# Will this change to a Trainium2 kernel pass its check?

The kernel runs 3 model parts in a row (persimmon, moonl, qwen317) on the 8 cores of one Trainium2 chip. It is written with Tile and Bass and kept as a source tree under src/, which a build step joins into one file. The check builds it, runs it in the instruction-level simulator with the race detector on, and compares the outputs with a reference. The source before the change passes.

## The change

~~~diff
--- a/src/common/places.py
+++ b/src/common/places.py
@@ -44,14 +44,15 @@
     "m_qT": (2, A + 10), "m_rot": (1.5, A + 12), "m_t1": (3, A + 13.5), "m_t2": (3, W + 121.5), "m_rotT": (1, W + 124.5),
     "m_qL": (5.75, A + 32), "m_p": (1.25, A + 56, A + 57.25, A + 58.5), "m_pT": (2, A + 18, A + 20), "m_mixL": (5.75, A + 24),
     "m_mixT": (2, A + 30), "m_one": (1 / 32, *(A + 55 + i / 32 for i in range(16))), "m_sq": (1, A + 38),
-    "m_x3": (6, A + 32), "m_h3": (2, A), "m_sqT": (2, A + 2), "m_x3_hi": (2, A + 4), "m_x3_lo": (2, A + 6), "m_root": (0.5, A + 8), "m_h3_all": (7.5, W + 88.5, W + 91, W + 96),
+    "m_x3": (6, A + 32), "m_h3": (2, A), "m_sqT": (2, A + 2), "m_x3_hi": (2, A + 4), "m_x3_lo": (2, A + 6), "m_root": (0.5, A + 8), "m_h3_all": (3.75, *(W + 88.5 + 3.75 * b for b in range(4))), "m_root_all": (2.5, W + 103.5),
+    "m_root_halves": (0.3125, A + 9.03125), "m_root_col": (1 / 32, A + 15.25),
     "m_hid": (5, A + 44), "m_hid_last": (0.125, A + 15), "m_th": (1.25, A + 10, A + 11.25), "m_gate": (1.25, A + 12.5, A + 13.75),
     "m_part": (3, W + 103.5, W + 88.5, A + 55, A + 58, W + 91.5), "m_arrived": (3, A, A + 3, A + 6, A + 16, A + 19), "m_y1": (3, W + 116),
 }
 QWEN = {
     "k_past": (4, A + 10, W + 106.5, W + 84, W + 110.5), "v_past": (16, W),
     "q_kT": (8, W + 16, A + 24), "q_w_qkv": (16, W + 60), "q_w_o": (8, W + 76),
-    "q_x_own": (0.75, A + 9.25), "q_mine": (1 / 32, A + 9), "q_xT_own": (0.375, W + 119), "q_xT": _const(4000, 3072), "q_yT": (0.375, W + 119.5),
+    "q_x_own": (0.75, A + 9.25), "q_mine": (1 / 32, A + 9), "q_over": (0.0625, A + 15.3125, A + 15.375), "q_eps_rows": (0.5, A + 13.9375), "q_eps": (1 / 32, A + 15.28125), "q_xT_own": (0.375, W + 119), "q_xT": _const(4000, 3072), "q_yT": (0.375, W + 119.5),
     "q_sqT": (3, W + 121), "q_h": (1, W + 31), "q_halves": (1, W + 32), "q_part": (1, W + 35), "q_arrived": (4, A + 39), "q_y2": (1, W + 44), "q_one": (0.125, W + 45),
     "q_qk": (1, W + 45.125), "q_u": (1, W + 46.125), "q_t": (1, W + 28), "q_sq2": (1, W + 29), "q_qkv": (0.75, W + 30),
     "q_qm": (1, A + 10), "q_p": (1, A + 11), "q_pT": (1, A + 12), "q_dot": (0.5, A + 13), "q_fresh": (0.0625, A + 13.5),
--- a/src/moonl/down.py
+++ b/src/moonl/down.py
@@ -42,6 +42,6 @@
     def add():
         for a, y in enumerate(ys):
             cols = slice(512 * a, 512 * a + 512)
-            ctx.nc.vector.tensor_tensor(plan.y[lo:hi, cols], y[lo:hi, :], plan.x3[lo:hi, cols], ALU.add)
+            ctx.nc.vector.scalar_tensor_tensor(plan.y[lo:hi, cols], y[lo:hi, :], plan.root_col[lo:hi, :], plan.x3[lo:hi, cols], ALU.mult, ALU.add)
     return add
 
--- a/src/moonl/oproj.py
+++ b/src/moonl/oproj.py
@@ -1,8 +1,7 @@
 from src.common import norms
-from src.common.exchange import gather_chunks
-from src.common.types import ACT, ALU, BF, ENGINES, F32, P
+from src.common.exchange import Exchange
+from src.common.types import ACT, ALU, BF, CORES, ENGINES, F32, P
 from src.moonl import config as c
-CHUNKS = (2, 4, 6)
 STEP = 3
 def blocks(ctx, plan, b):
     nc, n, y = ctx.nc, c.MY_TOKENS, ctx.mem.bank("m_x3T", [P, STEP, c.MY_TOKENS], F32, 4 + b)
@@ -17,33 +16,35 @@
     nc, n, count = ctx.nc, c.MY_TOKENS, c.KT // STEP
     own, sq = ctx.tile("m_h3", [P, c.KT, n], BF), ctx.tile("m_sqT", [P, c.KT, n], BF)
     plan.x3_hi, plan.x3_lo = ctx.tile("m_x3_hi", [P, c.KT, n], BF), ctx.tile("m_x3_lo", [P, c.KT, n], BF)
-    total, root = ctx.mem.bank("m_ss", [P, n], F32, 1), ctx.tile("m_root", [P, n], F32)
-    gain = lambda m: ctx.const.col("moonl_g_m", m)
+    total, plan.root = ctx.mem.bank("m_ss", [P, n], F32, 1), ctx.tile("m_root", [P, n], F32)
+    chunks = [ctx.tile("m_h3_all", [P, CORES, STEP * n], BF) for _ in range(count)]
+    plan.root_all = ctx.tile("m_root_all", [P, CORES, n], F32)
     def add_squares(b):
         for m in range(STEP * b, STEP * b + STEP):
             nc.tensor.matmul(total[:], ctx.const.ones[:], sq[:, m, :], start=m == 0, stop=m == c.KT - 1)
-    def halve(b, y):
-        part = slice(STEP * b, STEP * b + STEP)
-        nc.vector.tensor_copy(plan.x3_hi[:, part, :], y[:])
-        nc.vector.tensor_tensor(plan.x3_lo[:, part, :], y[:], plan.x3_hi[:, part, :], ALU.subtract)
-    with ctx.tc.manual_schedule(engines=ENGINES):
-        for b in range(count):
-            y = blocks(ctx, plan, b)
-            nc.scalar.activation(sq[:, STEP * b : STEP * b + STEP, :], y[:], ACT.Square)
+    with Exchange(ctx, [tile[:] for tile in [*chunks, plan.root_all]], "m_norm") as ex, ctx.tc.manual_schedule(engines=ENGINES):
+        for b, chunk in enumerate(chunks):
+            y, part = blocks(ctx, plan, b), slice(STEP * b, STEP * b + STEP)
+            for a in range(STEP):
+                nc.scalar.mul(own[:, STEP * b + a, :], y[:, a, :], ctx.const.col("moonl_g_m", STEP * b + a))
+            nc.scalar.activation(sq[:, part, :], y[:], ACT.Square)
+            ex.gather(chunk[:], own[:, part, :].rearrange("p k t -> p (k t)"))
             if b:
                 add_squares(b - 1)
-            if b < count - 1:
-                for a in range(STEP):
-                    nc.scalar.mul(own[:, STEP * b + a, :], y[:, a, :], gain(STEP * b + a))
-                halve(b, y)
+            nc.vector.tensor_copy(plan.x3_hi[:, part, :], y[:])
+            nc.vector.tensor_tensor(plan.x3_lo[:, part, :], y[:], plan.x3_hi[:, part, :], ALU.subtract)
         add_squares(count - 1)
-        norms.inverse_root(ctx, root[:], total[:], c.EPS, 1.0 / c.WIDTH)
-        for lo, hi in ((0, 2), (2, 6), (6, c.KT - STEP)):
-            nc.vector.tensor_tensor(own[:, lo:hi, :], own[:, lo:hi, :], root[:].unsqueeze(1).broadcast_to([P, hi - lo, n]), ALU.mult)
-        for a in range(STEP):
-            nc.vector.scalar_tensor_tensor(own[:, c.KT - STEP + a, :], y[:, a, :], gain(c.KT - STEP + a), root[:], ALU.mult, ALU.mult)
-        halve(count - 1, y)
-        plan.hg, plan.hg_arrived = gather_chunks(ctx, "m_norm", "m_h3_all", own[:].rearrange("p k t -> p (k t)"), n, CHUNKS)
+        norms.inverse_root(ctx, plan.root[:], total[:], c.EPS, 1.0 / c.WIDTH)
+        plan.hg = [(STEP * b, STEP * b + STEP, chunk) for b, chunk in enumerate(chunks)]
+        plan.hg_arrived = ex.gather(plan.root_all[:], plan.root[:])
+def root_column(ctx, plan):
+    nc, n, turned = ctx.nc, c.MY_TOKENS, ctx.mem.bank("m_root", [c.MY_TOKENS, 1], F32, 1)
+    halves, plan.root_col = ctx.tile("m_root_halves", [1, 2, n], BF), ctx.tile("m_root_col", [n, 1], F32)
+    nc.vector.tensor_copy(halves[:, 0, :], plan.root[0:1, :])
+    nc.vector.tensor_tensor(halves[:, 1, :], plan.root[0:1, :], halves[:, 0, :], ALU.subtract)
+    for k in range(2):
+        nc.tensor.matmul(turned[:], halves[:, k, :], ctx.const.ones[0:1, 0:1], start=k == 0, stop=k == 1)
+    nc.vector.tensor_copy(plan.root_col[:], turned[:])
 class Residual:
     def __init__(self, ctx, plan):
         self.ctx, self.plan, n = ctx, plan, c.MY_TOKENS
--- a/src/moonl/up.py
+++ b/src/moonl/up.py
@@ -32,16 +32,17 @@
                 if residual and lo == 0:
                     residual = residual.add(s)
         s.finish([plan.w_gu, *(h for _, _, h in plan.hg)], "full")
-        s.finish([plan.hid, *banks, *ths, *gates], "dve")
+        s.finish([plan.hid, plan.root_all, *banks, *ths, *gates], "dve")
         s.finish([plan.hid_last], "last")
 def _finish(ctx, plan, s, m, half, part, y, full, ths, gates):
     nc, pair = ctx.nc, s.count["dve"]
     th, gate = ths[pair % SLOTS], gates[pair % SLOTS]
     if part == 0:
-        s.wait("act", "full", full)
+        s.wait("dve", "full", full)
+        s.wait("act", "mid", s.add("mid", nc.vector.tensor_tensor(gate[:], y[:], plan.root_all[:, 4 * half : 4 * half + 4, :], ALU.mult)))
         s.wait("act", "dve", pair - SLOTS + 1)
-        s.wait("dve", "act", s.add("act", nc.scalar.activation(th[:], y[:], ACT.Tanh, scale=0.5)))
-        s.add("mid", nc.vector.scalar_tensor_tensor(gate[:], th[:], 1.0, y[:], ALU.add, ALU.mult))
+        s.wait("dve", "act", s.add("act", nc.scalar.activation(th[:], gate[:], ACT.Tanh, scale=0.5)))
+        s.add("mid", nc.vector.scalar_tensor_tensor(gate[:], th[:], 1.0, gate[:], ALU.add, ALU.mult))
         return
     out = plan.hid[:, m, :, 4 * half : 4 * half + 4, :].rearrange("p i r j -> p r i j")
     g4, u4 = (t.rearrange("p r (i j) -> p r i j", j=OWN) for t in (gate[:], y[:]))
--- a/src/qwen317/take.py
+++ b/src/qwen317/take.py
@@ -4,13 +4,16 @@
 from src.qwen317 import config as c
 OWN = slice(64, 80)
 BLOCKS = c.BEFORE // 128
-def prepare(ctx, plan, hi, lo):
+def prepare(ctx, plan, hi, lo, root):
     nc, mine = ctx.nc, ctx.mem.bank("q_mine", [P, 1], F32, 1)
     nc.tensor.matmul(mine[:], ctx.const.ones[OWN, :], plan.source[OWN, 16:17], start=True, stop=True)
     factor, plan.residual = ctx.tile("q_mine", [P, 1], F32), ctx.tile("q_x_own", [P, BLOCKS, c.BATCH], F32)
     nc.vector.tensor_copy(factor[:], mine[:])
     nc.vector.tensor_tensor(plan.residual[:], hi[:, :, OWN], lo[:, :, OWN], ALU.add)
-    nc.vector.tensor_scalar_mul(plan.residual[:], plan.residual[:], factor[:])
+    over = ctx.tile("q_over", [P, c.BATCH], F32)
+    nc.vector.reciprocal(over[:], root[:, OWN])
+    nc.vector.scalar_tensor_tensor(plan.residual[:], plan.residual[:], factor[:], over[:].unsqueeze(1).broadcast_to([P, BLOCKS, c.BATCH]),
+                                   ALU.mult, ALU.mult)
 def part(ctx, plan, hid, w_down):
     nc = ctx.nc
     ps, count = Banks(ctx, "q_part", [1]).next([P, BLOCKS, c.BATCH], F32), hid.shape[1]
@@ -37,12 +40,25 @@
     nc.vector.tensor_copy(y[:], ps[:])
     nc.scalar.activation(plan.squares[:].rearrange("p k (r b) -> p k r b", b=c.BATCH),
                          y[:].unsqueeze(2).broadcast_to([P, BLOCKS, times, c.BATCH]), ACT.Square)
+def epsilon(ctx, plan, root_all):
+    nc, over, times = ctx.nc, ctx.tile("q_over", [P, c.BATCH], F32), c.ROWS // c.BATCH
+    rows, column = ctx.tile("q_eps_rows", [1, 2, c.ROWS], BF), ctx.mem.bank("q_eps", [c.ROWS, 1], F32, 1)
+    plan.eps = ctx.tile("q_eps", [c.ROWS, 1], F32)
+    nc.vector.tensor_tensor(over[:], root_all[:, c.SOURCE, OWN], root_all[:, c.SOURCE, OWN], ALU.mult)
+    nc.vector.reciprocal(over[:], over[:])
+    by_row = lambda tile: tile.rearrange("p (r b) -> p r b", b=c.BATCH)
+    wide = over[0:1, :].unsqueeze(1).broadcast_to([1, times, c.BATCH])
+    nc.vector.tensor_copy(by_row(rows[:, 0, :]), wide)
+    nc.vector.tensor_tensor(by_row(rows[:, 1, :]), wide, by_row(rows[:, 0, :]), ALU.subtract)
+    for k in range(2):
+        nc.tensor.matmul(column[:], rows[:, k, :], ctx.const.ones[0:1, 0:1], start=k == 0, stop=k == 1)
+    nc.vector.tensor_scalar_mul(plan.eps[:], column[:], c.EPS)
 def norm(ctx, plan):
     nc, sums = ctx.nc, Banks(ctx, "q_ss", [1]).next([c.ROWS, 1], F32)
     one = plan.one = ctx.tile("q_one", [c.ROWS, 32], F32)
     for k in range(c.KT):
         nc.tensor.matmul(sums[:], plan.squares[:, k % BLOCKS, :], ctx.const.ones[:, 0:1], start=k == 0, stop=k == c.KT - 1)
-    nc.scalar.activation(one[:, 2:3], sums[:], ACT.Ln, bias=ctx.const.eps[c.EPS][:], scale=1.0 / c.WIDTH)
+    nc.scalar.activation(one[:, 2:3], sums[:], ACT.Ln, bias=plan.eps[:], scale=1.0 / c.WIDTH)
     nc.scalar.activation(one[:, 0:1], one[:, 2:3], ACT.Exp, scale=-0.5)
     nc.scalar.activation(one[:, 1:2], one[:, 2:3], ACT.Exp, scale=-1.0)
 
--- a/src/schedule.py
+++ b/src/schedule.py
@@ -86,7 +86,8 @@
     for quarter in range(4):
         q_loads.turn_keys(ctx, after, quarter, keys[quarter], ring)
     ctx.stage()
-    take.prepare(ctx, after, plan.x3_hi, plan.x3_lo)
+    m_oproj.root_column(ctx, plan)
+    take.prepare(ctx, after, plan.x3_hi, plan.x3_lo, plan.root)
     out.prepare(ctx, after)
     ctx.stage()
     ctx.stream.hold(plan.hg_arrived)
@@ -107,6 +108,7 @@
         q_loads.output(ctx, plan)
         output.store(1, plan.arrived)
         m_down.tile(ctx, before, 0)
+        take.epsilon(ctx, plan, before.root_all)
         m_down.tile(ctx, before, 1)
         take.total(ctx, plan)
         ps = q_heads.project(ctx, plan)
~~~

## Review

The diff rewrites the norm in src/moonl/oproj.py so that the root travels apart from the gains and is applied later in src/moonl/up.py and src/moonl/down.py. In src/moonl/down.py, a file of the diff, where do the tile y and plan.x3 meet, and which rows lo:hi does the addition take?

~~~text
$ cat -n src/moonl/down.py | sed -n '1,60p'
1	from src.common import order, sums
2	from src.common.arena import Banks
3	from src.common.exchange import Exchange
4	from src.common.pipeline import Pipeline
5	from src.common.types import ALU, BF, F32, OWN, P
6	from src.moonl import config as c
7	def begin(ctx, plan):
8	    plan.arrived = {i: ctx.tile("m_arrived", [P, c.WIDTH], BF) for i in range(c.TILES)}
9	    plan.y, plan.parts = ctx.tile("m_y1", [c.MY_TOKENS, c.WIDTH], BF), {}
10	    plan.pipe, plan.ring, plan.sums = Pipeline(ctx, "m_down"), Banks(ctx, "m_down", (0, 2, 3)), Banks(ctx, "m_sum", [6, 7, 1])
11	def tile(ctx, plan, i, engines=("act", "dve")):
12	    nc, part = ctx.nc, ctx.tile("m_part", [P, c.WIDTH], BF)
13	    banks = [plan.ring.next([P, 512], F32) for _ in range(c.WIDTH // 512)]
14	    with plan.pipe.section() as s:
15	        for a, y in enumerate(banks):
16	            cols = slice(512 * a, 512 * a + 512)
17	            for k in range(c.HT):
18	                last = nc.tensor.matmul(y[:], plan.hid[:, k, i].rearrange("p r j -> p (r j)"), plan.w_down[:, k, cols],
19	                                        start=k == 0, stop=k == c.HT - 1)
20	            engine = engines[(a + i) % len(engines)]
21	            s.wait(engine, "full", s.add("full", last))
22	            s.add(engine, nc.scalar.mul(part[:, cols], y[:], 0.5) if engine == "act" else nc.vector.tensor_scalar_mul(part[:, cols], y[:], 0.5))
23	            s.finish([y], engine)
24	        s.finish([plan.hid, plan.w_down], "full")
25	        s.finish([part], "act", "dve")
26	    plan.parts[i] = part
27	class Sends:
28	    def __init__(self, ctx, plan):
29	        self.ctx, self.plan = ctx, plan
30	    def first(self, tiles, behind):
31	        with Exchange(self.ctx, [tile[:] for tile in self.plan.arrived.values()], "m_down") as self.exchange:
32	            for i in tiles:
33	                self.tile(i)
34	                order.behind(self.ctx, self.exchange.trigger, behind, "the decode layer's rows go first")
35	    def tile(self, i):
36	        self.exchange.scatter(self.plan.arrived[i][:], self.plan.parts[i][:], "R (S j) f -> S (R j) f", j=OWN)
37	def collect(ctx, plan, tiles):
38	    n, lo, hi = c.MY_TOKENS, 32 * (OWN * min(tiles) // 32), OWN * (max(tiles) + 1)
39	    ys = [plan.sums.next([n, 512], F32) for _ in range(c.WIDTH // 512)]
40	    for a, y in enumerate(ys):
41	        sums.groups(ctx, y, lambda i: plan.arrived[i][:, 512 * a : 512 * a + 512], tiles, False)
42	    def add():
43	        for a, y in enumerate(ys):
44	            cols = slice(512 * a, 512 * a + 512)
45	            ctx.nc.vector.tensor_tensor(plan.y[lo:hi, cols], y[lo:hi, :], plan.x3[lo:hi, cols], ALU.add)
46	    return add
~~~

Line 45 shows the addition over rows lo:hi of plan.y, and line 10 takes banks by a class Banks imported on line 2 from src.common.arena. The diff adds banks m_root, q_eps at 1 and puts new tiles into places.py. In src/common/arena.py, how are banks and tiles placed?

~~~text
$ cat -n src/common/arena.py | sed -n '1,80p'
1	from contextlib import ExitStack
2	from src.common.places import PLACES, SBUF_KB
3	KB = 1024
4	BANK = 2 * KB
5	SIZE = {"bfloat16": 2, "float32": 4}
6	class Arena:
7	    def __init__(self, tc):
8	        self.stack, self.count, self.turns = ExitStack(), 0, {}
9	        self.sb = self.stack.enter_context(tc.sbuf_pool(name="arena", bufs=1))
10	        self.ps = self.stack.enter_context(tc.psum_pool(name="banks", bufs=1))
11	    def _tag(self, name):
12	        self.count += 1
13	        return f"{name}_{self.count}"
14	    def tile(self, name, shape, dtype):
15	        size, *slots = PLACES[name]
16	        turn = self.turns[name] = self.turns.get(name, -1) + 1
17	        offset, need = int(slots[turn % len(slots)] * KB), SIZE[dtype.name]
18	        for n in shape[1:]:
19	            need *= n
20	        assert need <= size * KB and offset + need <= SBUF_KB * KB and offset % 32 == 0, (name, need, size, offset)
21	        return self.sb.tile(shape, dtype, name=name, tag=self._tag(name), offset=offset)
22	    def bank(self, name, shape, dtype, bank):
23	        return self.ps.tile(shape, dtype, name=name, tag=self._tag(name), offset=bank * BANK)
24	    def close(self):
25	        self.stack.close()
26	class Banks:
27	    def __init__(self, ctx, name, banks):
28	        self.mem, self.name, self.banks, self.turn = ctx.mem, name, list(banks), 0
29	    def next(self, shape, dtype):
30	        bank = self.banks[self.turn % len(self.banks)]
31	        self.turn += 1
32	        return self.mem.bank(self.name, shape, dtype, bank)
~~~

The diff also edits src/schedule.py, where the root_column and take.epsilon calls are inserted and the take.prepare call gets plan.root as a further argument. In the schedule around both hunks, which stages, tiles and exchanges stand before and after root_column and epsilon?

~~~text
$ cat -n src/schedule.py | sed -n '58,135p'
58	        m_loads.o(ctx, plan, a - 1)
59	    if a == 1:
60	        m_loads.turn_lift(ctx, plan)
61	        q_loads.tables(ctx, later)
62	def moonl_begins(ctx, before, plan, a):
63	    plan.y0 = before.y
64	    if a < latent.CHUNKS:
65	        latent.squares(ctx, plan, a)
66	    if a == latent.CHUNKS - 1:
67	        latent.norm(ctx, plan)
68	def moonl(ctx, plan, after, finish_before):
69	    latent.turn_own(ctx, plan)
70	    latent.project(ctx, plan)
71	    with ctx.tc.manual_schedule(engines={mybir.EngineType.PE}):
72	        query.run(ctx, plan, lambda: latent.turn_all(ctx, plan))
73	        finish_before()
74	    output = exchange.Publish(ctx, "0", 0, plan.y0, [(0, p.TILES)])
75	    output.send()
76	    ctx.stream.hold(plan.lat_arrived)
77	    keys = [q_loads.keys(ctx, quarter) for quarter in range(4)]
78	    m_loads.o(ctx, plan, 2)
79	    m_loads.gate_up(ctx, plan)
80	    m_attention.run(ctx, plan)
81	    m_attention.lift(ctx, plan)
82	    ctx.stage()
83	    m_oproj.run(ctx, plan)
84	    ctx.stage()
85	    ring = Banks(ctx, "kT", [2, 3, 4, 5])
86	    for quarter in range(4):
87	        q_loads.turn_keys(ctx, after, quarter, keys[quarter], ring)
88	    ctx.stage()
89	    take.prepare(ctx, after, plan.x3_hi, plan.x3_lo)
90	    out.prepare(ctx, after)
91	    ctx.stage()
92	    ctx.stream.hold(plan.hg_arrived)
93	    m_loads.down(ctx, plan)
94	    q_loads.weights(ctx, after)
95	    q_loads.values(ctx, after)
96	    output.store(0)
97	    m_up.run(ctx, plan)
98	    ctx.stage()
99	    return output
100	def moonl_ends_and_qwen(ctx, before, plan, output):
101	    ctx.const.log_and_exp(ctx)
102	    m_down.begin(ctx, before)
103	    sends = m_down.Sends(ctx, before)
104	    with ctx.tc.manual_schedule(engines=ENGINES):
105	        take.part(ctx, plan, before.hid_last, before.w_down)
106	        ctx.stream.hold(plan.arrived)
107	        q_loads.output(ctx, plan)
108	        output.store(1, plan.arrived)
109	        m_down.tile(ctx, before, 0)
110	        m_down.tile(ctx, before, 1)
111	        take.total(ctx, plan)
112	        ps = q_heads.project(ctx, plan)
113	        take.norm(ctx, plan)
114	        q_heads.norm_and_turn(ctx, plan, ps)
115	        sends.first((0, 1), ctx.trigger)
116	        m_down.tile(ctx, before, 4)
117	        sends.tile(4)
118	        q_attention.queries(ctx, plan)
119	        m_down.collect(ctx, before, (0, 1))()
120	        exchange.publish(ctx, "1_a", 1, before.y, [(0, 2)])
121	        ctx.stage()
122	        m_down.tile(ctx, before, 2, ("act",))
123	        sends.tile(2)
124	        s = q_attention.scores(ctx, plan)
125	        q_attention.softmax(ctx, plan, s)
126	        m_down.tile(ctx, before, 3, ("act",))
127	        sends.tile(3)
128	        add = m_down.collect(ctx, before, (4,))
129	        q_attention.mix(ctx, plan)
130	        add()
131	        out.begin(ctx, plan, before.y)
132	        out.send(ctx, plan, before.y)
133	        m_down.collect(ctx, before, (2, 3))()
134	        warm.pe(ctx, 4, before.w_down[:, 0, :512], 2)
135	        out.store(ctx, plan)
~~~

Hazards: m_part's first slot W+103.5 (3 KB, diff's table) covers m_root_all's W+103.5 (2.5 KB), and epsilon would read root_all after tile 0; bank 1 serves q_eps, q_part and m_sum; m_root, m_root_col and q_over may share other bytes; waits in up.py may mix. Pipeline is imported at line 4 of down.py: what do section and finish tell the scheduler?

~~~text
$ cat -n src/common/pipeline.py | sed -n '1,75p'
1	ENGINE = {"act": "scalar", "dve": "vector"}
2	class Pipeline:
3	    def __init__(self, ctx, name, counters=("full", "act", "dve")):
4	        self.ctx, self.name, self.sections = ctx, name, 0
5	        for c in counters:
6	            if c not in ctx.counters:
7	                ctx.counters[c] = ctx.tc.alloc_semaphore(c)
8	        self.sem = {c: ctx.counters[c] for c in counters}
9	    def section(self):
10	        self.sections += 1
11	        return Section(self)
12	class Section:
13	    def __init__(self, pipe):
14	        self.nc, self.sem, self.done = pipe.ctx.nc, pipe.sem, {}
15	        self.count = dict.fromkeys(pipe.sem, 0)
16	        self.guard = pipe.ctx.tc.tile_critical(name=f"{pipe.name}_{pipe.sections}", done=self.done)
17	    def __enter__(self):
18	        self.guard.__enter__()
19	        return self
20	    def __exit__(self, *error):
21	        self.finish([], *self.count)
22	        return self.guard.__exit__(*error)
23	    def add(self, counter, instruction):
24	        instruction.then_inc(self.sem[counter], 1)
25	        self.count[counter] += 1
26	        return self.count[counter]
27	    def wait(self, engine, counter, count):
28	        if count > 0:
29	            getattr(self.nc, ENGINE.get(engine, engine)).wait_ge(self.sem[counter], count)
30	    def finish(self, tiles, *counters):
31	        for c in counters:
32	            if self.count[c]:
33	                self.done.setdefault((self.sem[c], self.count[c]), []).extend(tiles)
~~~

Lines 30 to 33 of pipeline.py show that finish only lists tiles as done at a semaphore's count, inside a tile_critical made at line 16 and entered at line 18; what the scheduler does with a section stands in the library. src/moonl/up.py is the diff's other Pipeline user: which counters and waits does _finish use, and where does the "dve" release of plan.root_all fall?

~~~text
$ cat -n src/moonl/up.py | sed -n '1,60p'
1	from src.common.arena import Banks
2	from src.common.pipeline import Pipeline
3	from src.common.types import ACT, ALU, BF, CORES, F32, OWN, P
4	from src.moonl import config as c
5	from src.moonl import oproj
6	RING, SLOTS = 6, 2
7	def run(ctx, plan):
8	    nc, n = ctx.nc, c.MY_TOKENS
9	    plan.hid = ctx.tile("m_hid", [P, c.HT, c.TILES, CORES, OWN], BF)
10	    plan.hid_last = ctx.tile("m_hid_last", [P, c.HT, OWN], BF)
11	    ring = Banks(ctx, "m_gu", range(2, 2 + RING))
12	    banks = [ring.next([P, 4, n], F32) for _ in range(RING)]
13	    ths, gates = ([ctx.tile(name, [P, 4, n], F32) for _ in range(SLOTS)] for name in ("m_th", "m_gate"))
14	    pairs, residual = [(m, half) for m in range(c.HT) for half in range(2)], oproj.Residual(ctx, plan)
15	    with Pipeline(ctx, "m_up", ("full", "act", "mid", "dve", "last")).section() as s:
16	        for group in (pairs[: RING // 2], *([pair] for pair in pairs[RING // 2 :])):
17	            ys = {}
18	            for m, half in group:
19	                at = pairs.index((m, half))
20	                s.wait("tensor", "dve", at - RING // 2 + 1)
21	                for part in range(2):
22	                    ys[m, half, part] = banks[(2 * at + part) % RING]
23	            for lo, hi, h in plan.hg:
24	                h4 = h[:].rearrange("p r (k t) -> p r k t", t=n)
25	                for (m, half, part), y in ys.items():
26	                    for k in range(lo, hi):
27	                        last = nc.tensor.matmul(y[:], plan.w_gu[:, part, k, 128 * m : 128 * m + 128], h4[:, 4 * half : 4 * half + 4, k - lo, :],
28	                                                start=k == 0, stop=k == c.KT - 1)
29	                    if hi == c.KT:
30	                        full = s.add("full", last)
31	                        _finish(ctx, plan, s, m, half, part, y, full, ths, gates)
32	                if residual and lo == 0:
33	                    residual = residual.add(s)
34	        s.finish([plan.w_gu, *(h for _, _, h in plan.hg)], "full")
35	        s.finish([plan.hid, *banks, *ths, *gates], "dve")
36	        s.finish([plan.hid_last], "last")
37	def _finish(ctx, plan, s, m, half, part, y, full, ths, gates):
38	    nc, pair = ctx.nc, s.count["dve"]
39	    th, gate = ths[pair % SLOTS], gates[pair % SLOTS]
40	    if part == 0:
41	        s.wait("act", "full", full)
42	        s.wait("act", "dve", pair - SLOTS + 1)
43	        s.wait("dve", "act", s.add("act", nc.scalar.activation(th[:], y[:], ACT.Tanh, scale=0.5)))
44	        s.add("mid", nc.vector.scalar_tensor_tensor(gate[:], th[:], 1.0, y[:], ALU.add, ALU.mult))
45	        return
46	    out = plan.hid[:, m, :, 4 * half : 4 * half + 4, :].rearrange("p i r j -> p r i j")
47	    g4, u4 = (t.rearrange("p r (i j) -> p r i j", j=OWN) for t in (gate[:], y[:]))
48	    s.wait("dve", "full", full)
49	    s.wait("dve", "mid", s.count["mid"])
50	    if half:
51	        s.add("last", nc.vector.tensor_tensor(plan.hid_last[:, m, :], g4[:, 3, c.TILES - 1], u4[:, 3, c.TILES - 1], ALU.mult))
52	    for a in range(4):
53	        last = nc.vector.tensor_tensor(out[:, a], g4[:, a], u4[:, a], ALU.mult)
54	    s.add("dve", last)
~~~

Line 35 plus the diff lists root_all as done at the "dve" count, while hid, listed alike, is read later by down.py line 18, so finish alone does not forbid a later read. The overlap with m_part's W+103.5 remains open. In src/common/places.py, a file of the diff, what else lies over the new tiles' bytes, and do m_part's slots stand as the hunk shows?

~~~text
$ cat -n src/common/places.py | sed -n '1,75p'
1	SBUF_KB = 207.5
2	W, A = 16.5, 145.0
3	def _const(byte, size):
4	    return (size / 1024, byte / 1024)
5	CONST = {
6	    "ident": _const(0, 256), "mask": _const(256, 256), "ones": _const(512, 256), "pick": _const(768, 32),
7	    "first_rows": _const(8096, 4096),
8	    "vec": _const(800, 480), "eps": (32 / 1024, 1280 / 1024, 1312 / 1024), "own16": _const(1344, 32), "own": _const(1376, 192),
9	    "source": _const(9248, 96), "vec_rows": _const(1632, 256), "vec_raw": _const(1888, 32), "vec_down": _const(1920, 64), "pick_i": _const(2848, 1152),
10	    "stats": (160 / 1024, *((2144 + 160 * i) / 1024 for i in range(4))),
11	    "rows": _const(4000, 4096),
12	    "b_up_row": _const(4000, 2048), "gb": _const(6048, 1024), "products": (0.5, 7072 / 1024, 7584 / 1024), "kind": _const(1984, 128), "rank": _const(2112, 32),
13	    "b_up_kinds": _const(16800, 64), "root_kinds": _const(16864, 32),
14	    "x_own": _const(8096, 4096),
15	    "q_raw": _const(8096, 1024), "q_raw_row": _const(9472, 1024), "own_row": _const(9120, 64), "head": _const(9184, 32), "head_block": _const(9216, 32),
16	    "table": _const(12192, 3072), "swing": _const(15264, 1536),
17	    "m_turn_k": _const(12192, 512), "m_turn_q": _const(12704, 512), "m_cs": _const(13216, 256),
18	    "spread": _const(7840, 256), "q_table": _const(13472, 2048), "of_batch": _const(15520, 1024),
19	}
20	PERSIMMON = {
21	    "w_qk_in": (4, *(W + 24 + 4 * n for n in range(4))), "w_v_in": (4, W + 40, W + 44), "w_qkv": (24, W),
22	    "w_o": (16, *(W + 24 + 16 * a for a in range(4))),
23	    "w_up": (16, *(W + 88.5 + 16 * m for m in range(2))),
24	    "w_down": (8, W, W + 8, W + 16, W + 120.5),
25	    "h": (24, A), "b_qkv": (1.5, A + 59.5), "bias": (1.5, W + 124.5), "moments": (1 / 32, 1568 / 1024, 1600 / 1024, 2784 / 1024, 2816 / 1024), "b_col": (1, A + 57),
26	    "x_half": (2, W + 88.5, W + 90.5), "x": (4, *(W + 92.5 + 4 * i for i in range(5))), "n1": (4, *(W + 112.5 + 4 * i for i in range(3))),
27	    "qT": (6, A + 24), "kT": (3, A + 30), "v": (3, A + 33), "sq": (2, A + 36), "qn": (2, A + 38, A + 40), "turned": (1, A + 42, A + 43),
28	    "tmp": (2, A + 44), "p": (1.5, A + 47, A + 48.5, A + 50), "pT": (1.5, A + 51.5, A + 53, A + 54.5),
29	    "one": (1 / 32, *(A + 56 + i / 32 for i in range(15))), "mix_out": (3, A + 56.5), "mix_in": (3, A + 59.5),
30	    "cs": (0.375, A + 46), "gain_swap": (0.125, A + 46.375), "gains": (0.25, A + 46.5), "gain_row": (0.25, A + 46.75),
31	    "shift": (1 / 32, A + 56.5 - 1 / 32), "minus_mean": (0.21875, A + 46.6875), "unit": (0.1875, A + 46.5),
32	    "sq2": (3, A + 51), "x1_hi": (3, A + 56.5), "x1_lo": (3, A + 32), "mean2": (0.375, A + 45), "root2": (0.375, A + 45.375),
33	    "rank_values": (0.375, A + 45.75), "rank_rounded": (0.1875, A + 46.125), "rank_all": (1.5, A + 36), "root_col": (1 / 32, A + 55.75, A + 55.75 + 1 / 32),
34	    "x1": (8, A + 24), "h2": (3.1875, A + 24), "h2_all": (6, A, A + 6, A + 12, A + 18),
35	    "hid": (12, A + 39), "relu": (1.5, A + 51, A + 52.5, A + 54), "y0": (4, A + 51),
36	    "part": (6, A + 56, A + 32), "arrived": (6, *(A + 6 * a for a in range(4))),
37	}
38	MOONL = {
39	    "m_w_q": (54, W + 24), "m_w_kv": (10.5, W + 78),
40	    "m_w_lift": (18, W + 88.5), "m_w_kT": (9, W + 106.5),
41	    "m_w_o": (12, W, W + 12, A + 39),
42	    "m_w_gu": (24, W + 24), "m_w_down": (12, W + 48),
43	    "m_n1": (3, W + 115.5), "m_h": (2, W + 118.5), "m_lat_own": (1, W + 120.5), "m_lat": (5, A), "m_latT": (5, A + 5),
44	    "m_qT": (2, A + 10), "m_rot": (1.5, A + 12), "m_t1": (3, A + 13.5), "m_t2": (3, W + 121.5), "m_rotT": (1, W + 124.5),
45	    "m_qL": (5.75, A + 32), "m_p": (1.25, A + 56, A + 57.25, A + 58.5), "m_pT": (2, A + 18, A + 20), "m_mixL": (5.75, A + 24),
46	    "m_mixT": (2, A + 30), "m_one": (1 / 32, *(A + 55 + i / 32 for i in range(16))), "m_sq": (1, A + 38),
47	    "m_x3": (6, A + 32), "m_h3": (2, A), "m_sqT": (2, A + 2), "m_x3_hi": (2, A + 4), "m_x3_lo": (2, A + 6), "m_root": (0.5, A + 8), "m_h3_all": (7.5, W + 88.5, W + 91, W + 96),
48	    "m_hid": (5, A + 44), "m_hid_last": (0.125, A + 15), "m_th": (1.25, A + 10, A + 11.25), "m_gate": (1.25, A + 12.5, A + 13.75),
49	    "m_part": (3, W + 103.5, W + 88.5, A + 55, A + 58, W + 91.5), "m_arrived": (3, A, A + 3, A + 6, A + 16, A + 19), "m_y1": (3, W + 116),
50	}
51	QWEN = {
52	    "k_past": (4, A + 10, W + 106.5, W + 84, W + 110.5), "v_past": (16, W),
53	    "q_kT": (8, W + 16, A + 24), "q_w_qkv": (16, W + 60), "q_w_o": (8, W + 76),
54	    "q_x_own": (0.75, A + 9.25), "q_mine": (1 / 32, A + 9), "q_xT_own": (0.375, W + 119), "q_xT": _const(4000, 3072), "q_yT": (0.375, W + 119.5),
55	    "q_sqT": (3, W + 121), "q_h": (1, W + 31), "q_halves": (1, W + 32), "q_part": (1, W + 35), "q_arrived": (4, A + 39), "q_y2": (1, W + 44), "q_one": (0.125, W + 45),
56	    "q_qk": (1, W + 45.125), "q_u": (1, W + 46.125), "q_t": (1, W + 28), "q_sq2": (1, W + 29), "q_qkv": (0.75, W + 30),
57	    "q_qm": (1, A + 10), "q_p": (1, A + 11), "q_pT": (1, A + 12), "q_dot": (0.5, A + 13), "q_fresh": (0.0625, A + 13.5),
58	    "q_mix": (0.1875, A + 13.625),
59	}
60	PLACES = CONST | PERSIMMON | MOONL | QWEN
~~~

Line 49 gives m_part's first slot W+103.5, and down.py line 12 takes a slot per tile; the diff puts m_root_all at W+103.5. So tile 0's m_part would claim root_all's bytes before epsilon reads them, if turn 0 falls there. The arena is an sbuf_pool (arena.py line 9): how does the Tile library treat overlapping tiles?

~~~text
$ grep -rnE 'overlap|[Rr]eleased|use.after|deadlock|[Cc]ycle' docs
(library or docs, not printed)
~~~

The search did not show the rule; docs/SKILL.md line 167 names, among its cases, manual_schedule for a trace with an engine that waits because of the scheduler's order, and pool.tile with an offset for a kernel that is short of SBUF or PSUM while certain tiles of it are at no time in use together. Where in lib/concourse does the library state how tiles placed by offset are released?

~~~text
$ grep -rnE '[Rr]eleased tile|after (it|its|the tile|being) .*releas|stale|same bytes|overlapping tile|offset=N|pinned|implicit(ly)? releas|[Dd]eadlock' lib/concourse
(library or docs, not printed)
~~~

The search showed places that deal with deadlocks, among them tile_raise_deadlock in tile_scheduler.py, but not the rule for overlapping offsets. Starting from docs/SKILL.md line 167, where do docs/ describe pool.tile with offset, tile slots and manual_schedule, and does a later tile at the same bytes wait for the last use of the earlier one?

~~~text
$ grep -rnE 'offset=|manual_schedule|slot_waits|slot wait|waits for (the )?(slot|tile|users)' docs
(library or docs, not printed)
~~~

docs/trainium-docs/programming-models/02-tile.md treats offsets from line 48 and manual_schedule from line 184: in such a region Tile goes on adding the waits for the data, so the wait survives. Does tile 0's first write wait for tiles written before it, a later-programmed read of root_all included?

~~~text
$ cat -n docs/trainium-docs/programming-models/02-tile.md | sed -n '44,72p'
(library or docs, not printed)
~~~

Line 48 of 02-tile.md says that, for tiles placed by offset, the first write of a tile is held until the last use of each tile previously written on the same bytes; line 62 gives a deadlock at the compile for a single instruction whose input tile and output tile differ but share bytes. So epsilon's read, placed after tile 0, would hold tile 0's part. Which lines in src/ take m_part, call m_down.tile, define ENGINES and forward ctx.tile to arena?

~~~text
$ grep -rnE '"m_part"|m_down|down\.tile\(|ENGINES =|self\.tile =|self\.mem|def tile\(|moonl_ends_and_qwen|TILES =|MY_TOKENS =|\bCORES\b.*=|\bn_layers|PLACES|def stage' src
src/moonl/down.py:10:    plan.pipe, plan.ring, plan.sums = Pipeline(ctx, "m_down"), Banks(ctx, "m_down", (0, 2, 3)), Banks(ctx, "m_sum", [6, 7, 1])
src/moonl/down.py:11:def tile(ctx, plan, i, engines=("act", "dve")):
src/moonl/down.py:12:    nc, part = ctx.nc, ctx.tile("m_part", [P, c.WIDTH], BF)
src/moonl/down.py:31:        with Exchange(self.ctx, [tile[:] for tile in self.plan.arrived.values()], "m_down") as self.exchange:
src/moonl/down.py:35:    def tile(self, i):
src/moonl/config.py:6:TILES = TOKENS // 128
src/moonl/config.py:10:MY_TOKENS = TILES * OWN
src/schedule.py:6:from src.moonl import down as m_down
src/schedule.py:100:def moonl_ends_and_qwen(ctx, before, plan, output):
src/schedule.py:102:    m_down.begin(ctx, before)
src/schedule.py:103:    sends = m_down.Sends(ctx, before)
src/schedule.py:109:        m_down.tile(ctx, before, 0)
src/schedule.py:110:        m_down.tile(ctx, before, 1)
src/schedule.py:116:        m_down.tile(ctx, before, 4)
src/schedule.py:119:        m_down.collect(ctx, before, (0, 1))()
src/schedule.py:122:        m_down.tile(ctx, before, 2, ("act",))
src/schedule.py:126:        m_down.tile(ctx, before, 3, ("act",))
src/schedule.py:128:        add = m_down.collect(ctx, before, (4,))
src/schedule.py:133:        m_down.collect(ctx, before, (2, 3))()
src/schedule.py:141:    moonl_ends_and_qwen(ctx, second, third, output)
src/common/ctx.py:8:        self.mem, self.stream, self.flip, self.counters = Arena(tc), Stream(self), 0, {}
src/common/ctx.py:10:    def tile(self, name, shape, dtype):
src/common/ctx.py:11:        return self.mem.tile(name, shape, dtype)
src/common/ctx.py:12:    def stage(self):
src/common/arena.py:2:from src.common.places import PLACES, SBUF_KB
src/common/arena.py:14:    def tile(self, name, shape, dtype):
src/common/arena.py:15:        size, *slots = PLACES[name]
src/common/arena.py:28:        self.mem, self.name, self.banks, self.turn = ctx.mem, name, list(banks), 0
src/common/arena.py:32:        return self.mem.bank(self.name, shape, dtype, bank)
src/common/places.py:49:    "m_part": (3, W + 103.5, W + 88.5, A + 55, A + 58, W + 91.5), "m_arrived": (3, A, A + 3, A + 6, A + 16, A + 19), "m_y1": (3, W + 116),
src/common/places.py:60:PLACES = CONST | PERSIMMON | MOONL | QWEN
src/common/exchange.py:87:            if arm.logical % CORES == 0:
src/common/types.py:7:ENGINES = {mybir.EngineType.PE, mybir.EngineType.Activation, mybir.EngineType.DVE}
src/common/types.py:8:CORES = 8
src/persimmon/config.py:6:TILES = TOKENS // 128
src/persimmon/config.py:11:MY_TOKENS = TILES * OWN
~~~

The grep shows down.py line 12 as the m_part taker, schedule.py line 109 as its first call, moonl_ends_and_qwen called once (line 141), and types.py line 7 holding PE, Activation and DVE: tile 0 takes slot 0, W+103.5. 02-tile.md describes manual_schedule from line 184 on: what happens when a written order contradicts a wait?

~~~text
$ cat -n docs/trainium-docs/programming-models/02-tile.md | sed -n '180,222p'
(library or docs, not printed)
~~~

Line 206 of 02-tile.md answers: the compile ends in a deadlock if the pool slot that an instruction needs is freed by nothing but an instruction written after it on its own engine. Tile 0's part write and epsilon's read of root_all stand in that order on DVE.

## Verdict

1. The change keeps root_all from src/moonl/oproj.py alive past src/moonl/up.py: take.epsilon reads it on DVE, inserted in src/schedule.py between lines 109 and 110, after m_down.tile 0.
2. Placement: m_root_all is 2.5 KB at W+103.5. m_part (src/common/places.py:49) is 3 KB with first slot W+103.5. arena.py:15-17 starts at slot 0; down.py:12 takes m_part, first at schedule.py:109, in a function called once (line 141). Tile 0 therefore lies on root_all.
3. Before, m_h3_all ended at W+96+7.5 = W+103.5, so m_part met none of it there. up.py's finish of root_all at "dve" does not end its life: hid, finished likewise, is read at down.py:18.
4. Now 02-tile.md:48 makes tile 0's first part write wait for root_all's last use, epsilon's multiply. The region at schedule.py:104 orders DVE (types.py:7), and down.py:22 writes part on ACT and DVE, ahead of epsilon. Each waits on the other; 02-tile.md:206 says such an order stops the compile.
5. Open: the first write of gate in up.py, on DVE, no longer comes behind ACT's "dve" wait; bank 1 is shared by q_eps and q_part; m_root_halves ends at A+9.34375 over q_x_own at A+9.25, for which Tile likely adds waits. The scheduler would stop before any of these runs, so they weigh less.

Forecast: deadlock.

## The check

~~~text
tile_stack_persimmon_moonl_qwen317.py: 46 modules, 1935 lines
E   concourse.bass_interp.DeadlockException: Deadlock detected!
E   Tile m_part_4696 (needed by I-6210, InstRemoteWaitInc from src/common/pipeline.py:18) is waiting for a slot of tag 'm_part_568' of pool 'arena' (bufs=1); live tiles on the bytes of that tag's free slots: m_root_all_3893.
E   If tiles on the same bytes must be live at the same time, give one of them other bytes, for example with offset= or a larger ring window.
Core 0 deadlocked waiting for tile slot m_part_4696 (space=SB, bytes=393216, tag=Some("m_part_568_arena_95")) in I-6210
(cores stuck: [0]; every core's waits and its program are in check.log)
1 failed
~~~

## Finding the cause

The check stopped with a tile-slot deadlock: m_part_4696, needed by I-6210, waits while m_root_all_3893 is live. Does what check.log prints about these two tiles and about other held instructions show another tile or bank in the cycle?

~~~text
$ grep -rnE 'm_root_all|m_part_4696|I-6210|q_eps|q_part|slot wait|waiting for' check.log
2:Core 0, ins I-6211, InstRemoteWaitInc from src/common/pipeline.py:18 deadlocked waiting for instruction I-6210, InstRemoteWaitInc from src/common/pipeline.py:18 to start in instruction I-6211
3:Core 0, ins I-6212, InstRemoteWaitInc from src/common/pipeline.py:18 deadlocked waiting for instruction I-6211, InstRemoteWaitInc from src/common/pipeline.py:18 to start in instruction I-6212
4:Core 0, ins I-6213, InstRemoteWaitInc from src/common/pipeline.py:18 deadlocked waiting for instruction I-6212, InstRemoteWaitInc from src/common/pipeline.py:18 to start in instruction I-6213
5:Core 0, ins I-6214, InstNoOp from src/common/pipeline.py:18 deadlocked waiting for instruction I-6212, InstRemoteWaitInc from src/common/pipeline.py:18 to start in instruction I-6214
6:Core 0, ins I-6214, InstNoOp from src/common/pipeline.py:18 deadlocked waiting for instruction I-6213, InstRemoteWaitInc from src/common/pipeline.py:18 to start in instruction I-6214
7:Core 0, ins I-6214, InstNoOp from src/common/pipeline.py:18 deadlocked waiting for instruction I-6210, InstRemoteWaitInc from src/common/pipeline.py:18 to start in instruction I-6214
8:Core 0, ins I-6214, InstNoOp from src/common/pipeline.py:18 deadlocked waiting for instruction I-6211, InstRemoteWaitInc from src/common/pipeline.py:18 to start in instruction I-6214
9:Core 0, ins I-4701, BassTileCriticalSection from src/common/pipeline.py:18 deadlocked waiting for instruction I-6212, InstRemoteWaitInc from src/common/pipeline.py:18 to start in instruction I-4701
10:Core 0, ins I-4701, BassTileCriticalSection from src/common/pipeline.py:18 deadlocked waiting for instruction I-6213, InstRemoteWaitInc from src/common/pipeline.py:18 to start in instruction I-4701
11:Core 0, ins I-4701, BassTileCriticalSection from src/common/pipeline.py:18 deadlocked waiting for instruction I-6210, InstRemoteWaitInc from src/common/pipeline.py:18 to start in instruction I-4701
12:Core 0, ins I-4701, BassTileCriticalSection from src/common/pipeline.py:18 deadlocked waiting for instruction I-6214, InstNoOp from src/common/pipeline.py:18 to start in instruction I-4701
13:Core 0, ins I-4701, BassTileCriticalSection from src/common/pipeline.py:18 deadlocked waiting for instruction I-6211, InstRemoteWaitInc from src/common/pipeline.py:18 to start in instruction I-4701
14:Core 0, ins I-4720, InstRemoteWaitInc from src/common/pipeline.py:22 deadlocked waiting for instruction I-4701, BassTileCriticalSection from src/common/pipeline.py:18 to start in instruction I-4720
15:Core 0, ins I-4721, InstRemoteWaitInc from src/common/pipeline.py:22 deadlocked waiting for instruction I-6210, InstRemoteWaitInc from src/common/pipeline.py:18 to complete in instruction I-4721
16:Core 0, ins I-4721, InstRemoteWaitInc from src/common/pipeline.py:22 deadlocked waiting for instruction I-4701, BassTileCriticalSection from src/common/pipeline.py:18 to start in instruction I-4721
[cut]
~~~

The overlap of m_root_all with m_part is confirmed by the message. In src/qwen317/take.py, a file of the diff, where is q_part's bank 1 read for the last time relative to epsilon?

~~~text
$ cat -n src/qwen317/take.py | sed -n '1,66p'
1	from src.common import exchange
2	from src.common.arena import Banks
3	from src.common.types import ACT, ALU, BF, CORES, F32, P
4	from src.qwen317 import config as c
5	OWN = slice(64, 80)
6	BLOCKS = c.BEFORE // 128
7	def prepare(ctx, plan, hi, lo, root):
8	    nc, mine = ctx.nc, ctx.mem.bank("q_mine", [P, 1], F32, 1)
9	    nc.tensor.matmul(mine[:], ctx.const.ones[OWN, :], plan.source[OWN, 16:17], start=True, stop=True)
10	    factor, plan.residual = ctx.tile("q_mine", [P, 1], F32), ctx.tile("q_x_own", [P, BLOCKS, c.BATCH], F32)
11	    nc.vector.tensor_copy(factor[:], mine[:])
12	    nc.vector.tensor_tensor(plan.residual[:], hi[:, :, OWN], lo[:, :, OWN], ALU.add)
13	    over = ctx.tile("q_over", [P, c.BATCH], F32)
14	    nc.vector.reciprocal(over[:], root[:, OWN])
15	    nc.vector.scalar_tensor_tensor(plan.residual[:], plan.residual[:], factor[:], over[:].unsqueeze(1).broadcast_to([P, BLOCKS, c.BATCH]),
16	                                   ALU.mult, ALU.mult)
17	def part(ctx, plan, hid, w_down):
18	    nc = ctx.nc
19	    ps, count = Banks(ctx, "q_part", [1]).next([P, BLOCKS, c.BATCH], F32), hid.shape[1]
20	    for b in range(BLOCKS):
21	        cols = slice(128 * b, 128 * b + 128)
22	        for k in range(count):
23	            nc.tensor.matmul(ps[:, b, :], w_down[:, k, cols], hid[:, k, :], start=k == 0, stop=k == count - 1)
24	    own, plan.xT = ctx.tile("q_xT_own", [P, BLOCKS, c.BATCH], BF), ctx.tile("q_xT", [P, CORES, BLOCKS * c.BATCH], BF)
25	    nc.vector.scalar_tensor_tensor(own[:], ps[:], 0.5, plan.residual[:], ALU.mult, ALU.add)
26	    plan.arrived = exchange.gather(ctx, "take", plan.xT[:], own[:].rearrange("p k b -> p (k b)"))
27	    plan.h = ctx.tile("q_h", [P, c.KT, 2 * c.BATCH], BF)
28	    nc.vector.memset(plan.h[:], 0.0)
29	def total(ctx, plan):
30	    nc, n = ctx.nc, BLOCKS * c.BATCH
31	    ps = Banks(ctx, "q_x", [4]).next([P, BLOCKS, c.BATCH], F32)
32	    for r in range(CORES):
33	        nc.tensor.matmul(ps[:].rearrange("p k b -> p (k b)"), ctx.const.ident[:], plan.xT[:, r, :], start=r == 0, stop=r == CORES - 1)
34	    y = ctx.tile("q_yT", [P, BLOCKS, c.BATCH], BF)
35	    plan.squares, times = ctx.tile("q_sqT", [P, BLOCKS, c.ROWS], BF), c.ROWS // c.BATCH
36	    gains = ctx.const.cols("qwen317_g_a", c.KT)
37	    for lo, hi in ((0, BLOCKS), (BLOCKS, c.KT)):
38	        nc.vector.tensor_tensor(plan.h[:, lo:hi, : c.BATCH], ps[:, : hi - lo, :],
39	                                gains[:, lo:hi].unsqueeze(2).broadcast_to([P, hi - lo, c.BATCH]), ALU.mult)
40	    nc.vector.tensor_copy(y[:], ps[:])
41	    nc.scalar.activation(plan.squares[:].rearrange("p k (r b) -> p k r b", b=c.BATCH),
42	                         y[:].unsqueeze(2).broadcast_to([P, BLOCKS, times, c.BATCH]), ACT.Square)
43	def epsilon(ctx, plan, root_all):
44	    nc, over, times = ctx.nc, ctx.tile("q_over", [P, c.BATCH], F32), c.ROWS // c.BATCH
45	    rows, column = ctx.tile("q_eps_rows", [1, 2, c.ROWS], BF), ctx.mem.bank("q_eps", [c.ROWS, 1], F32, 1)
46	    plan.eps = ctx.tile("q_eps", [c.ROWS, 1], F32)
47	    nc.vector.tensor_tensor(over[:], root_all[:, c.SOURCE, OWN], root_all[:, c.SOURCE, OWN], ALU.mult)
48	    nc.vector.reciprocal(over[:], over[:])
49	    by_row = lambda tile: tile.rearrange("p (r b) -> p r b", b=c.BATCH)
50	    wide = over[0:1, :].unsqueeze(1).broadcast_to([1, times, c.BATCH])
51	    nc.vector.tensor_copy(by_row(rows[:, 0, :]), wide)
52	    nc.vector.tensor_tensor(by_row(rows[:, 1, :]), wide, by_row(rows[:, 0, :]), ALU.subtract)
53	    for k in range(2):
54	        nc.tensor.matmul(column[:], rows[:, k, :], ctx.const.ones[0:1, 0:1], start=k == 0, stop=k == 1)
55	    nc.vector.tensor_scalar_mul(plan.eps[:], column[:], c.EPS)
56	def norm(ctx, plan):
57	    nc, sums = ctx.nc, Banks(ctx, "q_ss", [1]).next([c.ROWS, 1], F32)
58	    one = plan.one = ctx.tile("q_one", [c.ROWS, 32], F32)
59	    for k in range(c.KT):
60	        nc.tensor.matmul(sums[:], plan.squares[:, k % BLOCKS, :], ctx.const.ones[:, 0:1], start=k == 0, stop=k == c.KT - 1)
61	    nc.scalar.activation(one[:, 2:3], sums[:], ACT.Ln, bias=plan.eps[:], scale=1.0 / c.WIDTH)
62	    nc.scalar.activation(one[:, 0:1], one[:, 2:3], ACT.Exp, scale=-0.5)
63	    nc.scalar.activation(one[:, 1:2], one[:, 2:3], ACT.Exp, scale=-1.0)
~~~

The message names m_root_all alone as live on the awaited bytes, and take.py line 25 shows q_part's reader on DVE ahead of q_eps, so bank 1 is not in the cycle. The place at A+51 is a candidate; y0 lies there (places.py line 35), and its Publish is made at schedule.py line 74 and sent at line 75. When does src/common/exchange.py stop reading it?

~~~text
$ cat -n src/common/exchange.py | sed -n '1,80p'
1	from concourse import mybir
2	from concourse.replica_groups import get_cc_xor_peer_info
3	from src.common import order
4	from src.common.types import BF, CORES, GROUP, OWN, P
5	class Exchange:
6	    def __init__(self, ctx, outs, stream):
7	        self.ctx = ctx
8	        self.block = ctx.tc.collective(replica_groups=GROUP, shared_outs=outs, sems=len(outs), stream=stream)
9	    def __enter__(self):
10	        self.handle, self.sent = self.block.__enter__(), 0
11	        return self
12	    def __exit__(self, *error):
13	        return self.block.__exit__(*error)
14	    def _send(self, out, in_, **pattern):
15	        cc, sem = self.handle, self.handle.sems[self.sent]
16	        self.sent += 1
17	        inc = cc.remote_dma_broadcast_einops(out, in_, remote_sem=sem, **pattern)
18	        self.trigger = cc.last_trigger
19	        return cc.wait_inc(sem, inc, acquire=[out])
20	    def gather(self, out, in_, pattern="R p f -> S p R f", **sizes):
21	        return self._send(out, in_, repeat=pattern, sizes=sizes or None)
22	    def scatter(self, out, in_, pattern="R p S f -> S p R f", **sizes):
23	        return self._send(out, in_, rearrange=pattern, sizes=sizes or None)
24	def gather(ctx, stream, out, in_, pattern="R p f -> S p R f", **sizes):
25	    with Exchange(ctx, [out], stream) as ex:
26	        wait = ex.gather(out, in_, pattern, **sizes)
27	    ctx.trigger = ex.trigger
28	    return wait
29	def scatter(ctx, stream, out, in_, pattern="R p S f -> S p R f", **sizes):
30	    with Exchange(ctx, [out], stream) as ex:
31	        wait = ex.scatter(out, in_, pattern, **sizes)
32	    ctx.trigger = ex.trigger
33	    return wait
34	def gather_chunks(ctx, stream, place, own, n, counts):
35	    cuts = [sum(counts[:k]) for k in range(len(counts) + 1)]
36	    chunks = [(lo, hi, ctx.tile(place, [P, CORES, (hi - lo) * n], BF)) for lo, hi in zip(cuts, cuts[1:])]
37	    with Exchange(ctx, [tile[:] for _, _, tile in chunks], stream) as ex:
38	        for lo, hi, tile in chunks:
39	            last = ex.gather(tile[:], own[:, lo * n : hi * n])
40	    return chunks, last
41	def to_rank0(ctx, stream, pieces, wholes, own=lambda: None, then=lambda: None, engines=(mybir.EngineType.Pool, mybir.EngineType.SP)):
42	    tc = ctx.tc
43	    with tc.collective(replica_groups=GROUP, shared_outs=wholes, sems=1, stream=stream) as cc:
44	        (got,) = cc.sems
45	        for arm in tc.SwitchCoreId(list(engines), n=128):
46	            rank = arm.logical % CORES
47	            if rank:
48	                peer = get_cc_xor_peer_info(arm.logical, rank)
49	                for slot, mine in pieces:
50	                    cc.remote_dma(slot(rank), mine, remote_sem=got, pid=peer.peer_pid, routing_id=peer.peer_routing_id,
51	                                  dma_engine_mask=peer.peer_dma_mask)
52	            else:
53	                total = sum(bin(get_cc_xor_peer_info(arm.logical + r, r).peer_dma_mask).count("1") for r in range(1, CORES))
54	                cc.wait_entry_barrier(synchronizes=wholes)
55	                own()
56	                cc.wait_inc(got, total * len(pieces), acquire=wholes)
57	                then()
58	class Publish:
59	    def __init__(self, ctx, name, n, y, blocks, direct=False):
60	        self.ctx, self.name, at, half = ctx, name, 0, y.shape[-1] // 2
61	        whole = ctx.nc.dram_tensor(f"whole_{name}", [sum(hi - lo for lo, hi in blocks), CORES, OWN, y.shape[-1]], BF)
62	        self.pieces, self.own, self.stores = [], [], []
63	        for lo, hi in blocks:
64	            part, mine, one = whole[at : at + hi - lo], y[OWN * lo : OWN * hi, :], hi - lo == 1
65	            self.pieces.append((lambda rank, part=part, one=one: part[0, rank] if one else part[:, rank], mine))
66	            if direct:
67	                rows = [(ctx.outs[n][128 * i + OWN : 128 * i + 128, :], part[i - lo, 1:].rearrange("r j f -> (r j) f")) for i in range(lo, hi)]
68	                self.own += [(ctx.outs[n][128 * i : 128 * i + OWN, :], y[OWN * i : OWN * i + OWN, :]) for i in range(lo, hi)]
69	            else:
70	                rows = [(ctx.outs[n][128 * lo : 128 * hi, :], part.rearrange("i r j f -> (i r j) f"))]
71	                self.own.append((self.pieces[-1][0](0), mine))
72	            cuts = [slice(None)] if direct else [slice(0, half), slice(half, None)]
73	            self.stores += [(out[:, a], in_[:, a]) for out, in_ in rows for a in cuts]
74	            at += hi - lo
75	        self.flat = whole[:, :, :, :].rearrange("i r j f -> (i r j) f")
76	    def _copy(self, pairs, queue):
77	        return [queue.dma_start(out=out, in_=in_) for out, in_ in pairs]
78	    def run(self, pieces=(), wholes=()):
79	        sync = self.ctx.nc.sync
80	        to_rank0(self.ctx, f"publish_{self.name}", [*pieces, *self.pieces], [*wholes, self.flat],
~~~

In the rest of the file, which does Publish's store read after the send, the tile named y0 or another buffer?

~~~text
$ cat -n src/common/exchange.py | sed -n '81,160p'
81	                 lambda: self._copy(self.own, sync), lambda: self._copy(self.stores, sync))
82	    def send(self):
83	        to_rank0(self.ctx, f"publish_{self.name}", self.pieces, [self.flat], lambda: self._copy(self.own, self.ctx.nc.gpsimd),
84	                 engines=(mybir.EngineType.Pool,))
85	    def store(self, n, behind=None):
86	        for arm in self.ctx.tc.SwitchCoreId([mybir.EngineType.SP], n=128):
87	            if arm.logical % CORES == 0:
88	                (dma,) = self._copy([self.stores[n]], self.ctx.nc.sync)
89	                if behind is None:
90	                    order.queued(self.ctx, dma, self.ctx.stream.last, "the loads have the DMA engines")
91	                else:
92	                    order.after(self.ctx, dma, behind, "others have the DMA engines")
93	def publish(ctx, name, n, y, blocks, direct=False, **others):
94	    Publish(ctx, name, n, y, blocks, direct).run(**others)
~~~

Publish in exchange.py reads y0 in send (lines 82 to 84), called at schedule.py line 75, while store (line 88) copies from the DRAM buffer whole. So places.py shows A+51 to A+53.5 used by Persimmon tiles such as relu and y0, while m_w_o's last slot ends at A+51 and m_part's third slot begins at A+55. Does moving m_root_all there let the check pass?

The message names m_part_4696 waiting for the slot held by m_root_all_3893. places.py puts m_root_all (2.5 KB) at W+103.5, the start of m_part's first slot. At schedule.py line 109, m_down.tile 0 takes that slot (down.py line 12), and Tile makes its first write wait for the last use of root_all. That use is the multiply at take.py line 47, called by the added take.epsilon after tile 0. DVE's order is fixed by the region at schedule.py line 104, so that multiply stands behind tile 0's section, while the section, I-4701, waits for I-6210 (check.log line 11), which needs the slot. The cycle was set off by the place W+103.5 in the m_root_all entry together with the later read in epsilon.

~~~diff
--- a/src/common/places.py
+++ b/src/common/places.py
@@ -44,7 +44,7 @@
     "m_qT": (2, A + 10), "m_rot": (1.5, A + 12), "m_t1": (3, A + 13.5), "m_t2": (3, W + 121.5), "m_rotT": (1, W + 124.5),
     "m_qL": (5.75, A + 32), "m_p": (1.25, A + 56, A + 57.25, A + 58.5), "m_pT": (2, A + 18, A + 20), "m_mixL": (5.75, A + 24),
     "m_mixT": (2, A + 30), "m_one": (1 / 32, *(A + 55 + i / 32 for i in range(16))), "m_sq": (1, A + 38),
-    "m_x3": (6, A + 32), "m_h3": (2, A), "m_sqT": (2, A + 2), "m_x3_hi": (2, A + 4), "m_x3_lo": (2, A + 6), "m_root": (0.5, A + 8), "m_h3_all": (3.75, *(W + 88.5 + 3.75 * b for b in range(4))), "m_root_all": (2.5, W + 103.5),
+    "m_x3": (6, A + 32), "m_h3": (2, A), "m_sqT": (2, A + 2), "m_x3_hi": (2, A + 4), "m_x3_lo": (2, A + 6), "m_root": (0.5, A + 8), "m_h3_all": (3.75, *(W + 88.5 + 3.75 * b for b in range(4))), "m_root_all": (2.5, A + 51),
     "m_root_halves": (0.3125, A + 9.03125), "m_root_col": (1 / 32, A + 15.25),
     "m_hid": (5, A + 44), "m_hid_last": (0.125, A + 15), "m_th": (1.25, A + 10, A + 11.25), "m_gate": (1.25, A + 12.5, A + 13.75),
     "m_part": (3, W + 103.5, W + 88.5, A + 55, A + 58, W + 91.5), "m_arrived": (3, A, A + 3, A + 6, A + 16, A + 19), "m_y1": (3, W + 116),
~~~

The scheduler likely builds the kernel, since m_part's first slot no longer meets root_all, and A+51 to A+53.5 lies clear of m_w_o, m_hid and m_part. The run likely passes; the remaining doubt is the order of gate writes in up.py and the numerical match.

~~~text
tile_stack_persimmon_moonl_qwen317.py: 46 modules, 1935 lines
Relative error of output 0 in the simulator: 3.818e-03
Relative error of output 1 in the simulator: 5.214e-03
Relative error of output 2 in the simulator: 5.512e-03
1 passed
~~~

## Why

In src/common/places.py the change put m_root_all at W+103.5, where m_part's first slot begins. In src/schedule.py m_down.tile 0, which takes that slot, stands before the added take.epsilon, whose multiply at take.py line 47 reads root_all on DVE. Both lie in a manual_schedule region that lists DVE. There, by 02-tile.md, a build deadlocks if an instruction's pool slot is freed by nothing but a later one on its own engine. The message has m_part_4696 waiting while m_root_all_3893 is live; moving m_root_all alone to A+51 passed. Neither an earlier epsilon nor a build without the region was tried.

Root_all on m_part's bytes, read after tile 0 in DVE's written order, stopped the build; m_h3_all, sharing bytes with m_part but read in up.py before m_down.tile, held before the change and in the passing version.

Read before the verdict: src/moonl/down.py:1-60, src/common/arena.py:1-80, src/schedule.py:58-135, src/common/pipeline.py:1-75, src/moonl/up.py:1-60, src/common/places.py:1-75, docs/trainium-docs/programming-models/02-tile.md:44-72, docs/trainium-docs/programming-models/02-tile.md:180-222.
